# Will this change to a Trainium2 kernel pass its check?

The kernel runs 3 model parts in a row (ast, sdxl, stablelm) on the 8 cores of one Trainium2 chip. It is written with Tile and Bass and kept as a source tree under src/, which a build step joins into one file. The check builds it, runs it in the instruction-level simulator with the race detector on, and compares the outputs with a reference. The source before the change passes.

## The change

~~~diff
--- a/src/common/spreadffn.py
+++ b/src/common/spreadffn.py
@@ -6,24 +6,23 @@
 THIRDS = HALF // 16
 TILES = CORES * TOK // P
 DEPTH = 4
-def share(env, hT, kt, places, busy):
+def share(env, hT, kt, places):
     halves = []
     for a in range(2):
         half = env.net.region(places[a], CORES * kt * HALF).rearrange("p (r f) -> p r f", r=CORES)
         arrival = env.net.gather(half, hT[:, a].rearrange("p k t -> p (k t)"), "R p f -> S p R f")
         halves.append(half.rearrange("p r (k i t) -> p k i r t", k=kt, t=16))
-    keep_warm(env, busy)
     return halves, arrival
-def hidden(env, halves, places, kt, tiles, weights, cols, keys):
+def hidden(env, halves, places, kt, tiles, weights, cols, keys, aside):
     nc, mem = env.nc, env.mem
     hid = mem.tile("hid", [P, tiles, TOK // 16, CORES, 16], BF16)
     banks = [[mem.bank([P, THIRDS, CORES * 16], F32) for _ in weights] for _ in range(DEPTH)]
     gelus = [mem.tile("gelu", [P, THIRDS, CORES * 16], F32) for _ in range(3)]
-    biases = [cols[key] for key in keys]
+    biases, done = [cols[key] for key in keys], []
     with Section(env, "hidden", ("pe", "act", "dve")) as s:
         for n, (a, m) in enumerate((a, m) for a in range(2) for m in range(tiles)):
             if n >= DEPTH:
-                s.dve.wait(nc.tensor, n - DEPTH + 1)
+                s.dve.wait(nc.tensor, done[n - DEPTH])
             for w, ps in zip(weights, banks[n % DEPTH]):
                 for k in range(kt):
                     last = nc.tensor.matmul(ps[:], lhsT=w.at(k, m * P, (m + 1) * P), rhs=halves[a][:, k], start=k == 0, stop=k == kt - 1)
@@ -31,16 +30,17 @@
             (gate, up), gelu = banks[n % DEPTH], gelus[n % 3]
             s.pe.wait(nc.scalar, 2 * n + 1)
             if n >= 3:
-                s.dve.wait(nc.scalar, n - 2)
+                s.dve.wait(nc.scalar, done[n - 3])
             s.act.did(nc.scalar.activation(gelu[:], gate[:], ACT.Gelu_apprx_tanh, bias=biases[0][:, m : m + 1]))
             s.pe.wait(nc.vector, 2 * n + 2)
             s.act.wait(nc.vector, n + 1)
             out = hid[:, m, THIRDS * a : THIRDS * (a + 1)].rearrange("p i s t -> p i (s t)")
-            s.dve.did(nc.vector.scalar_tensor_tensor(out, up[:], biases[1][:, m : m + 1], gelu[:], op0=ALU.add, op1=ALU.mult))
+            done.append(s.dve.did(nc.vector.scalar_tensor_tensor(out, up[:], biases[1][:, m : m + 1], gelu[:], op0=ALU.add, op1=ALU.mult)))
+            aside(n, s)
         s.pe.release(*(env.net.tiles[place] for place in places), *(slot for w in weights for _, _, slot in w.pieces))
         s.dve.release(hid, cols.tile, *(ps for pair in banks for ps in pair), *gelus)
     return hid
-def down(env, x, row, hid, w, blocks, places, out, stats, extra=None, aside=None):
+def down(env, x, row, hid, w, blocks, places, out, stats, extra=None):
     nc, mem, tiles, got = env.nc, env.mem, hid.shape[1], {}
     def product(b):
         n0, n1 = blocks[b]
@@ -59,8 +59,6 @@
             s.pe.release(hid, *(slot for _, _, slot in w.pieces))
         got[b] = env.net.region(places[b], CORES * (n1 - n0), rows=TOK).rearrange("p (r d) -> p r d", r=CORES)
         env.net.scatter(got[b], part[:], "R (S j) i d -> S (i j) R d", j=16)
-        if aside:
-            aside(b)
     def total(b):
         n0, n1 = blocks[b]
         if b == len(blocks) - 1:
--- a/src/schedule.py
+++ b/src/schedule.py
@@ -39,9 +39,9 @@
     y1 = mem.tile("x2", [TOK, LM_D], BF16)
     def at_gates():
         env.net.result("y0", y0[:, :AST_D], outs[0])()
-        lm.scoped(lm.load)
+        lm.scoped(lm.load_rest)
     stats = sdxl.run(
         y0, stats, y1, at_queries=lambda: lm.scoped(lm.tables.build),
-        at_gates=at_gates, aside=lm.aside)
+        next_layer=(lambda: lm.scoped(lm.load_first), at_gates, lambda: lm.scoped(lm.fold_first), lm.aside))
     lm.run(y1, stats, lambda: env.net.result("y1", y1[:, :SDXL_D], outs[1]))
 
--- a/src/sdxl/config.py
+++ b/src/sdxl/config.py
@@ -6,7 +6,7 @@
 MEM_D = 2048
 MEM_KT = MEM_D // 128
 EPS = 1e-5
-ARRIVAL = 34
+ARRIVAL = 22
 MEM_PAIRS = 2
 EIGHTHS = ("core_a", "core_b", "hbm")
 SHARDS = {
--- a/src/sdxl/ffn.py
+++ b/src/sdxl/ffn.py
@@ -1,22 +1,26 @@
 from src.common import acttables, norm, spreadffn
 from src.common.env import BF16, P
 from src.common.norm import Stats
+from src.common.warm import keep_warm
 from src.sdxl.config import ARRIVAL, D, DOWN_BLOCKS, DOWN_CUTS, DOWN_PLACES, EPS, KT, MINE, UP_CUTS
 PLACES = ("r2a", "r2b")
-def run(env, x, stats, cols, row, out, at_gates, aside):
+def run(env, x, stats, cols, row, out, loads, at_gates, waiting, aside):
     env.stream.narrow(env.mem.late_end)
     weights = [env.stream.load(env.ins["sdxl_w_" + n], UP_CUTS) for n in ("gate", "up")]
     w_down = env.stream.load(env.ins["sdxl_w_down"], DOWN_CUTS, run=1)
+    loads()
     hT = env.mem.tile("hT", [P, 2, KT, spreadffn.HALF], BF16)
     norm.to_features(env, x, D, stats, EPS, cols["g_m"], cols["b_m"], hT[:].rearrange("p a k t -> p k a t"))
     acttables.use(env, acttables.GELU)
-    halves, arrival = spreadffn.share(env, hT, KT, PLACES, ARRIVAL)
+    halves, arrival = spreadffn.share(env, hT, KT, PLACES)
     env.stream.hold_for(arrival)
     at_gates()
-    hid = spreadffn.hidden(env, halves, PLACES, KT, MINE // P, weights, cols, ("b_gate", "b_up"))
+    waiting()
+    keep_warm(env, ARRIVAL)
+    hid = spreadffn.hidden(env, halves, PLACES, KT, MINE // P, weights, cols, ("b_gate", "b_up"), aside)
     acttables.use(env, acttables.EXP)
     stats = Stats(env, out.shape[0])
     again = {0: out[:, :480], 1: out[:, 480:768]}
-    spreadffn.down(env, x, row, hid, w_down, DOWN_BLOCKS, DOWN_PLACES, out, stats, lambda b: b in again and stats.add(again[b]), aside)
+    spreadffn.down(env, x, row, hid, w_down, DOWN_BLOCKS, DOWN_PLACES, out, stats, lambda b: b in again and stats.add(again[b]))
     return stats
 
--- a/src/sdxl/layer.py
+++ b/src/sdxl/layer.py
@@ -9,12 +9,12 @@
         self.env = env
         self.cols = Columns(env, small, pick("g_a", "b_a", "g_c", "b_c", "g_m", "b_m"), pick("b_gate", "b_up"))
         self.rows = {n: row(env, small, ins["sdxl_" + n], n) for n in ("b_o", "b_co", "b_down")}
-    def run(self, x, stats, out, at_queries, at_gates, aside):
+    def run(self, x, stats, out, at_queries, next_layer):
         env, cols, rows, self.env.mem.scope = self.env, self.cols, self.rows, "sdxl"
         env.nc.vector.tensor_copy(x[:, AST_D:], x[:, : D - AST_D])
         source = memory.Memory(env)
         x, stats = self_attention.run(env, x, stats, source, cols, rows["b_o"])
         at_queries()
         x, stats = cross_attention.run(env, x, stats, source, cols, rows["b_co"])
-        return ffn.run(env, x, stats, cols, rows["b_down"], out, at_gates, aside)
+        return ffn.run(env, x, stats, cols, rows["b_down"], out, *next_layer)
 
--- a/src/stablelm/config.py
+++ b/src/stablelm/config.py
@@ -14,6 +14,7 @@
 EPS = 1e-6
 TILES = [(0, 128), (128, 256), (256, 320)]
 NEVER = -(2.0**100)
+FOLD_AT = 4
 EIGHTHS = ("core_a", "core_b", "hbm")
 SHARDS = {"stablelm_w_" + n: (None, EIGHTHS) for n in "qkvo"} | {"stablelm_b_" + n: (EIGHTHS,) for n in "qkv"}
 CUTS = [(0, D // 128, 0, MINE)]
--- a/src/stablelm/fold.py
+++ b/src/stablelm/fold.py
@@ -3,7 +3,7 @@
 REST = AGAIN - FULL * KT
 class Folded:
     def __init__(self, env, small):
-        mem, self.env = env.mem, env
+        mem, self.env, self.parts = env.mem, env, []
         self.vectors = mem.tile("g_b", [P, 2, 2, KT], BF16)
         for j, name in enumerate(("stablelm_g_a", "stablelm_b_a")):
             v = env.ins[name]
@@ -12,9 +12,9 @@
             small.add(self.vectors, self.vectors[FULL : FULL + 1, j, 1, :REST], v[SRC + FULL * KT :].unsqueeze(0))
     def clear(self):
         self.env.nc.vector.memset(self.vectors[:], 0.0)
-    def load(self):
-        env, self.parts = self.env, []
-        for n in "qkv":
+    def load(self, names):
+        env = self.env
+        for n in names:
             w = env.ins["stablelm_w_" + n]
             first = env.stream.load(w[:SRC, :], [(0, KT, 0, MINE)])
             again = env.stream.load_again(w[SRC:, :], FULL, KT, MINE)
@@ -24,23 +24,34 @@
         self.gains = mem.tile("gains", [P, 2, KT], F32)
         env.nc.vector.tensor_copy(self.gains[:], self.vectors[:, 0])
         self.tile = mem.tile("folded", [P, 3, KT, MINE], BF16)
-    def fold(self, which):
-        first, again = self.parts[which]
-        for k in range(KT):
-            t = self.env.mem.tile("scaled", [P, MINE], F32)
-            self.env.nc.vector.tensor_scalar(t[:], first.at(k, 0, MINE), self.gains[:, 0, k : k + 1], None, op0=ALU.mult)
-            self.env.nc.vector.scalar_tensor_tensor(
+    def scaled(self):
+        return [self.env.mem.tile("scaled", [P, MINE], F32) for _ in range(3)]
+    def fold(self, which, steps=range(KT), s=None, scaled=None):
+        (first, again), nc = self.parts[which], self.env.nc
+        scaled = scaled or self.scaled()
+        for k in steps:
+            t = scaled[k % 3]
+            last = nc.vector.tensor_scalar(t[:], first.at(k, 0, MINE), self.gains[:, 0, k : k + 1], None, op0=ALU.mult)
+            if s:
+                s.dve.wait(nc.vector, s.dve.did(last))
+            last = nc.vector.scalar_tensor_tensor(
                 self.tile[:, which, k, :], again.at(k, 0, MINE), self.gains[:, 1, k : k + 1], t[:], op0=ALU.mult, op1=ALU.add)
-    def biases(self, cols):
-        env, nc, mem = self.env, self.env.nc, self.env.mem
-        ps, out = mem.bank([P, 3 * PAIRS], F32), mem.tile("bias", [P, 3 * PAIRS], F32)
-        for which, parts in enumerate(self.parts):
-            for m in range(PAIRS):
-                for j, part in enumerate(parts):
-                    for k in range(KT):
-                        nc.tensor.matmul(
-                            ps[:, which * PAIRS + m : which * PAIRS + m + 1], lhsT=part.at(k, m * P, (m + 1) * P), rhs=self.vectors[:, 1, j, k : k + 1],
-                            start=j == 0 and k == 0, stop=j == 1 and k == KT - 1)
-        nc.vector.tensor_tensor(out[:], ps[:], cols, op=ALU.add)
-        return out
+            if s:
+                s.dve.did(last)
+                s.dve.touch(t, self.tile, self.gains, first.pieces[0][2], again.pieces[0][2])
+    def products(self, which):
+        bank = self.env.mem.bank([P, PAIRS], F32)
+        for m in range(PAIRS):
+            for j, part in enumerate(self.parts[which]):
+                for k in range(KT):
+                    self.env.nc.tensor.matmul(
+                        bank[:, m : m + 1], lhsT=part.at(k, m * P, (m + 1) * P), rhs=self.vectors[:, 1, j, k : k + 1],
+                        start=j == 0 and k == 0, stop=j == 1 and k == KT - 1)
+        return bank
+    def biases(self, which, cols):
+        at = slice(which * PAIRS, (which + 1) * PAIRS)
+        if which == 0:
+            self.bias = self.env.mem.tile("bias", [P, 3 * PAIRS], F32)
+        bank = self.products(which)
+        self.env.nc.vector.tensor_tensor(self.bias[:, at], bank[:], cols[:, at], op=ALU.add)
 
--- a/src/stablelm/layer.py
+++ b/src/stablelm/layer.py
@@ -1,6 +1,6 @@
 from src.common.vectors import Columns
 from src.stablelm import attention, enter, qkv
-from src.stablelm.config import CUTS, PAIRS
+from src.stablelm.config import CUTS, FOLD_AT, KT, PAIRS
 from src.stablelm.fold import Folded
 from src.stablelm.out import Output
 from src.stablelm.tables import Tables
@@ -14,23 +14,27 @@
         before, self.env.mem.scope = self.env.mem.scope, "lm"
         work()
         self.env.mem.scope = before
-    def load(self):
-        self.folded.load()
+    def load_first(self):
+        self.folded.load("qk")
+    def load_rest(self):
+        self.folded.load("v")
         self.w_o = self.env.stream.load(self.env.ins["stablelm_w_o"], CUTS, run=PAIRS)
-    def aside(self, b):
-        if b == 0:
-            self.scoped(self.folded.weights)
-        if b < 2:
-            self.scoped(lambda: self.folded.fold(b))
+    def fold_first(self):
+        self.folded.weights()
+        for which in range(2):
+            self.folded.fold(which)
+            self.folded.biases(which, self.cols.tile[:])
+        self.scaled = self.folded.scaled()
+    def aside(self, n, s):
+        if FOLD_AT <= n < FOLD_AT + KT // 2:
+            self.folded.fold(2, range(2 * (n - FOLD_AT), 2 * (n - FOLD_AT) + 2), s, self.scaled)
     def run(self, x, stats, send_y1):
         env, t, self.env.mem.scope = self.env, self.tables, "lm"
         halves, slices = enter.run(env, x, stats)
-        self.folded.fold(2)
         store_y1 = send_y1()
-        self.cols.get("b_q")
-        bias = self.folded.biases(self.cols.tile[:])
-        keep_warm(env, 10)
-        outs = qkv.run(env, self.folded.tile, halves, bias, t)
+        self.folded.biases(2, self.cols.tile[:])
+        keep_warm(env, 4)
+        outs = qkv.run(env, self.folded.tile, halves, self.folded.bias, t)
         store_y1()
         attention.run(env, *outs, t, Output(env, self.w_o, slices, t).tile)
 
--- a/src/stablelm/plan.py
+++ b/src/stablelm/plan.py
@@ -4,7 +4,7 @@
 def buffers():
     setup = "ast1.up"
     table = (
-        ("cols", 4 * 6, 1, "setup", "lm.qkv"), ("packed", 2 * P, 1, "setup", "lm.qkv"), ("bias", 4 * 6, 1, "lm.norm", "lm.qkv"),
+        ("cols", 4 * 6, 1, "setup", "lm.qkv"), ("packed", 2 * P, 1, "setup", "lm.qkv"), ("bias", 4 * 6, 1, "sdxl.gate_up", "lm.qkv"),
         ("g_b", 2 * 4 * KT, 1, "setup", "lm.qkv"), ("gains", 4 * 2 * KT, 1, "sdxl.gate_up", "lm.qkv"),
         ("folded", 2 * 3 * KT * MINE, 1, "sdxl.gate_up", "lm.qkv"), ("scaled", 4 * MINE, 3, "sdxl.gate_up", "lm.qkv"),
         ("pick", 2 * (2 * P + OWN), 1, setup, "lm.attend"), ("swap", 2 * P, 1, setup, "lm.qkv"), ("mask32", 4 * P, 1, setup, "sdxl.norm"), ("mask", 2 * P, 1, setup, "lm.attend"),
~~~

## Review

The change moves the next layer's fold of q and k before the hidden section and that of v into it, and loads the q and k weights earlier. Which files does the source hold, and under which folders?

~~~text
$ wc -l src/*
    1 src/NAME
   13 src/ast/attention.py
   12 src/ast/config.py
   58 src/ast/ffn.py
   28 src/ast/layer.py
   23 src/ast/plan.py
  206 src/build.py
    4 src/common/acttables.py
   54 src/common/arena.py
  124 src/common/attend.py
   18 src/common/consts.py
   34 src/common/crossattend.py
   34 src/common/env.py
   25 src/common/exchange.py
   43 src/common/norm.py
   11 src/common/order.py
   19 src/common/plan.py
   22 src/common/project.py
   65 src/common/qkv.py
   10 src/common/residual.py
   37 src/common/section.py
   44 src/common/selfattention.py
   23 src/common/small.py
   76 src/common/spreadffn.py
   67 src/common/stream.py
   56 src/common/vectors.py
    5 src/common/warm.py
   10 src/main.py
   46 src/schedule.py
   21 src/sdxl/config.py
   14 src/sdxl/cross_attention.py
   21 src/sdxl/ffn.py
   19 src/sdxl/layer.py
   47 src/sdxl/memory.py
   21 src/sdxl/plan.py
   19 src/sdxl/self_attention.py
   59 src/stablelm/attention.py
   19 src/stablelm/config.py
   20 src/stablelm/enter.py
   45 src/stablelm/fold.py
   35 src/stablelm/layer.py
   20 src/stablelm/out.py
   19 src/stablelm/plan.py
   37 src/stablelm/qkv.py
   48 src/stablelm/tables.py
 1632 total
~~~

The listing shows 45 files, among them src/common/section.py with 37 lines, which sets how manual engine sections wait. How do did, wait, touch and release of a Section work, and what does did return?

~~~text
$ cat -n src/common/section.py | sed -n '1,37p'
1	class Steps:
2	    def __init__(self, env, name):
3	        self.env, self.sem, self.count, self.released, self.touched = env, env.semaphore(name), 0, {}, {}
4	    def did(self, instruction):
5	        instruction.then_inc(self.sem, 1)
6	        self.count += 1
7	        return self.count
8	    def mark(self, instruction):
9	        return self, self.did(instruction)
10	    def wait(self, engine, step):
11	        engine.wait_ge(self.sem, step)
12	    def touch(self, *tiles):
13	        self.touched.update({id(tile): (tile, self.count) for tile in tiles})
14	    def release(self, *tiles, at=None):
15	        self.released.setdefault((self.sem, at or self.count), []).extend(tile[:] for tile in tiles)
16	class Section:
17	    def __init__(self, env, name, engines):
18	        self.env, self.name, self.done = env, name, {}
19	        self.steps = {e: Steps(env, e) for e in engines}
20	        for engine, steps in self.steps.items():
21	            setattr(self, engine, steps)
22	    def need(self, engine, mark):
23	        steps, step = mark
24	        if steps in self.steps.values():
25	            steps.wait(engine, step)
26	    def __enter__(self):
27	        self.critical = self.env.tc.tile_critical(name=self.name, done=self.done)
28	        self.critical.__enter__()
29	        return self
30	    def __exit__(self, *error):
31	        for steps in self.steps.values():
32	            for tile, step in steps.touched.values():
33	                steps.release(tile, at=step)
34	            for key, tiles in steps.released.items():
35	                self.done.setdefault(key, []).extend(tiles)
36	            self.done.setdefault((steps.sem, steps.count), [])
37	        return self.critical.__exit__(*error)
~~~

Steps.did returns its count after the increment (lines 4 to 7), and touch records a tile with the current count for release (lines 12 to 13, 31 to 34). The hidden section waits dve counts, bound to n in the old code and to done now; fold writes scaled and folded. How does src/common/stream.py place weight loads into slots, and which order or waits does it set on them?

~~~text
$ cat -n src/common/stream.py | sed -n '1,67p'
1	from src.common.env import BF16, P
2	from src.common.order import after
3	ALIGN = 64
4	class Weight:
5	    def __init__(self, pieces):
6	        self.pieces, self.given = pieces, []
7	    def at(self, k, c0, c1, step=1):
8	        for (k0, k1, n0, n1), view, _ in self.pieces:
9	            if k0 <= k < k1 and n0 <= c0 and c1 <= n1:
10	                return view[:, k - k0, c0 - n0 : c1 - n0 : step]
11	        raise KeyError((k, c0, c1))
12	    def slots(self, c0, c1):
13	        return [slot for (_, _, n0, n1), _, slot in self.pieces if n0 < c1 and c0 < n1]
14	    def finished(self, column):
15	        ready = [slot for (_, _, _, n1), _, slot in self.pieces if n1 <= column and slot not in self.given]
16	        self.given += ready
17	        return ready
18	class Stream:
19	    def __init__(self, env, base, end, in_flight=4):
20	        self.env, self.base, self.end, self.head = env, base, end, base
21	        self.sems = [env.tc.alloc_semaphore("stream%d" % i) for i in range(in_flight)]
22	        self.count, self.gates, self.between = 0, [], {}
23	    def place(self, size):
24	        size = -(-size // ALIGN) * ALIGN
25	        if self.head + size > self.end:
26	            self.head = self.base
27	        at, self.head = self.head, self.head + size
28	        return at
29	    def narrow(self, base):
30	        self.base, self.head = base, max(self.head, base)
31	    def load(self, dram, cuts, run=None):
32	        env, kt = self.env, dram.shape[0] // P
33	        run = run or kt
34	        tiled = dram.rearrange("(r p i) n -> p r i n", p=P, i=run)
35	        pieces = []
36	        for k0, k1, n0, n1 in cuts:
37	            n = (k1 - k0) * (n1 - n0)
38	            slot = env.mem.pool.tile([P, n], BF16, name="w", offset=self.place(2 * n))
39	            view = slot[:].rearrange("p (k n) -> p k n", k=k1 - k0)
40	            if run == kt:
41	                    src = tiled[:, 0, k0:k1, n0:n1]
42	            else:
43	                view = slot[:].rearrange("p (r i n) -> p r i n", i=run, n=n1 - n0)
44	                src = tiled[:, k0 // run : k1 // run, :, n0:n1]
45	            sem = self.sems[self.count % len(self.sems)]
46	            self.count += 1
47	            with env.tc.tile_critical(name="stream", done={(sem, 16): [slot[:]]}):
48	                for marker in self.gates:
49	                    after(env, env.tc.active_crit_inst, marker)
50	                env.nc.sync.dma_start(out=view, in_=src).then_inc(sem, 16)
51	            self.gates = []
52	            if self.count in self.between:
53	                self.between.pop(self.count).issue(env.nc.sync)
54	            pieces.append(((k0, k1, n0, n1), slot[:].rearrange("p (k n) -> p k n", k=k1 - k0), slot))
55	        return Weight(pieces)
56	    def load_again(self, dram, full, kt, n):
57	        env, rest = self.env, dram.shape[0] - full * kt
58	        slot = env.mem.pool.tile([P, kt, n], BF16, name="w", offset=self.place(2 * kt * n))
59	        env.nc.gpsimd.memset(slot[64:], 0.0)
60	        sem = self.sems[self.count % len(self.sems)]
61	        self.count += 1
62	        with env.tc.tile_critical(name="stream", done={(sem, 32): [slot[:]]}):
63	            env.nc.sync.dma_start(out=slot[:full], in_=dram[: full * kt, :].rearrange("(p k) n -> p k n", k=kt)).then_inc(sem, 16)
64	            env.nc.sync.dma_start(out=slot[full : full + 1, :rest, :], in_=dram[full * kt :, :].unsqueeze(0)).then_inc(sem, 16)
65	        return Weight([((0, kt, 0, n), slot[:], slot)])
66	    def hold_for(self, marker):
67	        self.gates.append(marker)
~~~

Stream.place wraps a ring (lines 23 to 28). Hazards so far: ring slots of q, k, v over gate, up, down; bias columns without cols.get. How does src/common/arena.py lay out the buffers, and what does it check for overlaps?

~~~text
$ cat -n src/common/arena.py | sed -n '1,54p'
1	ALIGN = 64
2	BANK = 2048
3	RINGS = {
4	    "one": (0, 1, 2, 3, 4, 5, 6, 7),
5	    "scores": (0, 2), "turned": (4, 5), "mixed": (6, 7),
6	    "second": (4, 5),
7	    "spare": (0, 1, 2, 3),
8	    "cross": (0, 2), "cross_turned": (4, 5), "cross_mixed": (6, 7),
9	    "lm_product": (0, 1, 2, 3, 4, 5), "lm_turn": (6, 7),
10	    "lm_scores": (0, 1), "lm_turned": (2, 3), "lm_mixed": (4, 5), "lm_out": (6, 7),
11	}
12	def place(buffers, stages, late):
13	    at = {name: i for i, name in enumerate(stages)}
14	    placed, offsets, ends = [], {}, []
15	    is_late = lambda key: at[buffers[key][2]] >= at[late]
16	    for key in sorted(buffers, key=lambda key: (is_late(key), -buffers[key][0])):
17	        if is_late(key) and not ends:
18	            ends.append(max(o + n for o, n, _, _ in placed))
19	        size, copies, first, last = buffers[key]
20	        size = -(-size // ALIGN) * ALIGN
21	        born, dies = at[first], at[last]
22	        assert born <= dies, key
23	        offsets[key] = []
24	        for _ in range(copies):
25	            taken = sorted((o, o + n) for o, n, b, d in placed if b <= dies and born <= d)
26	            spot = 0
27	            for lo, hi in taken:
28	                if spot + size <= lo:
29	                    break
30	                spot = max(spot, hi)
31	            placed.append((spot, size, born, dies))
32	            offsets[key].append(spot)
33	    return offsets, ends[0], max(o + n for o, n, _, _ in placed)
34	class Arena:
35	    def __init__(self, stack, tc, buffers, stages, late):
36	        self.offsets, self.early_end, self.late_end = place(buffers, stages, late)
37	        self.limits = {key: entry[0] for key, entry in buffers.items()}
38	        self.turn, self.ring_turn = dict.fromkeys(self.offsets, 0), dict.fromkeys(RINGS, 0)
39	        self.scope = ""
40	        self.pool = stack.enter_context(tc.sbuf_pool(name="arena", bufs=1))
41	        self.psum = stack.enter_context(tc.psum_pool(name="banks", bufs=1))
42	    def tile(self, name, shape, dtype):
43	        key = (self.scope, name) if (self.scope, name) in self.offsets else ("", name)
44	        size = 4 if "32" in str(dtype) else 2
45	        for n in shape[1:]:
46	            size *= n
47	        assert size <= self.limits[key], (key, size, self.limits[key])
48	        spots = self.offsets[key]
49	        self.turn[key] += 1
50	        return self.pool.tile(shape, dtype, name=name, offset=spots[(self.turn[key] - 1) % len(spots)])
51	    def bank(self, shape, dtype, ring="one"):
52	        places = RINGS[ring]
53	        self.ring_turn[ring] += 1
54	        return self.psum.tile(shape, dtype, name=ring, offset=BANK * places[(self.ring_turn[ring] - 1) % len(places)])
~~~

The question on bias columns without cols.get is open. In src/schedule.py, where are the stream, its base and end, and the order of the layers set?

~~~text
$ cat -n src/schedule.py | sed -n '1,46p'
1	from src.ast import layer as ast_layer
2	from src.ast.config import D as AST_D
3	from src.common import acttables, consts, plan
4	from src.common.arena import Arena
5	from src.common.env import BF16, F32, SBUF_BYTES, TOK, Env
6	from src.common.exchange import Net
7	from src.common.small import Small
8	from src.common.stream import Stream
9	from src.sdxl import layer as sdxl_layer
10	from src.sdxl.config import D as SDXL_D
11	from src.stablelm import layer as stablelm_layer
12	from src.stablelm.config import D as LM_D
13	def run(stack, tc, ins, outs):
14	    env = Env(tc, ins, outs)
15	    mem = env.mem = Arena(stack, tc, plan.buffers(), plan.stages(), plan.LATE)
16	    env.stream = Stream(env, mem.early_end, SBUF_BYTES)
17	    env.net = Net(env, stack, plan.REGIONS, plan.RESULTS, plan.EXCHANGES)
18	    stack.enter_context(tc.manual_schedule())
19	    acttables.use(env, acttables.EXP)
20	    first, rest, others = Small(env, "small0"), Small(env, "small1"), Small(env, "small2")
21	    consts.build(env)
22	    x, stats = ast_layer.enter(env)
23	    vectors = ast_layer.Vectors(env, first, rest)
24	    sdxl, lm = sdxl_layer.Layer(env, others), stablelm_layer.Layer(env, others)
25	    asts = [ast_layer.Layer(env, i, vectors) for i in range(2)]
26	    env.stream.between = {1: first, 6: rest} | {11 + i: group for i, group in enumerate(others.split(2))}
27	    lm.folded.clear()
28	    x, stats = asts[0].attention(x, stats)
29	    mem.scope = "ast0"
30	    x, stats = asts[0].ffn(x, stats, mem.tile("x_end", [TOK, AST_D], F32))
31	    x, stats = asts[1].attention(x, stats)
32	    lm.scoped(lm.tables.prepare)
33	    mem.scope = "ast"
34	    y0 = mem.tile("y0", [TOK, SDXL_D], BF16)
35	    for cols in (sdxl.cols, lm.cols):
36	        cols.get(next(iter(cols.at)))
37	    _, stats = asts[1].ffn(x, stats, y0, again=(slice(0, 384), slice(384, 512)))
38	    mem.scope = "lm"
39	    y1 = mem.tile("x2", [TOK, LM_D], BF16)
40	    def at_gates():
41	        env.net.result("y0", y0[:, :AST_D], outs[0])()
42	        lm.scoped(lm.load)
43	    stats = sdxl.run(
44	        y0, stats, y1, at_queries=lambda: lm.scoped(lm.tables.build),
45	        at_gates=at_gates, aside=lm.aside)
46	    lm.run(y1, stats, lambda: env.net.result("y1", y1[:, :SDXL_D], outs[1]))
~~~

Lines 35 and 36 of src/schedule.py call get on sdxl.cols and lm.cols before sdxl.run, so the later cols.get that the change drops is likely not needed. In src/common/env.py, how are semaphores and copies made?

~~~text
$ cat -n src/common/env.py | sed -n '1,34p'
1	from concourse import mybir
2	F32 = mybir.dt.float32
3	BF16 = mybir.dt.bfloat16
4	ALU = mybir.AluOpType
5	ACT = mybir.ActivationFunctionType
6	AXIS = mybir.AxisListType
7	CORES = 8
8	P = 128
9	TOK = 96
10	HEAD = 64
11	SBUF_BYTES = 212736
12	class Env:
13	    def __init__(self, tc, ins, outs):
14	        self.tc, self.nc, self.outs = tc, tc.nc, outs
15	        self.ins = {name: handle[:] for name, handle in ins.items()}
16	        self.ident = None
17	        self.mem = None
18	        self.stream = None
19	        self.net = None
20	        self.epsilons, self.semaphores = {}, {}
21	    def semaphore(self, name):
22	        if name not in self.semaphores:
23	            self.semaphores[name] = self.tc.alloc_semaphore("steps_" + name)
24	        return self.semaphores[name]
25	    def copy(self, out, in_, engine):
26	        if engine == "act":
27	            return self.nc.scalar.copy(out, in_)
28	        return self.nc.vector.tensor_copy(out, in_)
29	    def epsilon(self, eps, t):
30	        if eps not in self.epsilons:
31	            tile = self.mem.tile("eps", [P, 1], F32)
32	            self.nc.vector.memset(tile[:], eps)
33	            self.epsilons[eps] = tile
34	        return self.epsilons[eps][:t, :]
~~~

For the arithmetic of the slots: what do the lines of src/sdxl/config.py say of sizes and cuts?

~~~text
$ grep -rnE . src/sdxl/config.py
1:D = 1280
2:KT = D // 128
3:HEADS = 20
4:HIDDEN = 5120
5:MINE = HIDDEN // 8
6:MEM_D = 2048
7:MEM_KT = MEM_D // 128
8:EPS = 1e-5
9:ARRIVAL = 34
10:MEM_PAIRS = 2
11:EIGHTHS = ("core_a", "core_b", "hbm")
12:SHARDS = {
13:    "sdxl_w_gate": (None, EIGHTHS), "sdxl_b_gate": (EIGHTHS,),
14:    "sdxl_w_up": (None, EIGHTHS), "sdxl_b_up": (EIGHTHS,),
15:    "sdxl_w_down": (EIGHTHS, None),
16:}
17:SQUARE_CUTS = [(k, k + 5, n, n + D // 2) for n in (0, D // 2) for k in (0, 5)]
18:UP_CUTS = [(0, 5, 0, MINE), (5, 10, 0, MINE)]
19:DOWN_CUTS = [(0, 3, 0, D), (3, 5, 0, D)]
20:DOWN_BLOCKS = [(0, 480), (480, 960), (960, 1280)]
21:DOWN_PLACES = ("r0a", "r0b", "r1a")
~~~

What values do KT, MINE, SRC, AGAIN, FULL and PAIRS have in src/stablelm/config.py?

~~~text
$ grep -rnE . src/stablelm/config.py
1:D = 2048
2:SRC = 1280
3:KT = SRC // 128
4:AGAIN = D - SRC
5:FULL = AGAIN // KT
6:OWN = 48
7:SLOTS = 7
8:TOKENS = 320
9:WIDE = SLOTS * OWN
10:HEADS = 4
11:MINE = HEADS * 64
12:PAIRS = HEADS // 2
13:TURN = 8
14:EPS = 1e-6
15:TILES = [(0, 128), (128, 256), (256, 320)]
16:NEVER = -(2.0**100)
17:EIGHTHS = ("core_a", "core_b", "hbm")
18:SHARDS = {"stablelm_w_" + n: (None, EIGHTHS) for n in "qkvo"} | {"stablelm_b_" + n: (EIGHTHS,) for n in "qkv"}
19:CUTS = [(0, D // 128, 0, MINE)]
~~~

The ring order gate, up, down, q, k, v, o stays; v is now read inside hidden. Which stages and common buffers does src/common/plan.py set?

~~~text
$ cat -n src/common/plan.py | sed -n '1,19p'
1	from src.ast import plan as ast_plan
2	from src.common.env import P
3	from src.sdxl import plan as sdxl_plan
4	from src.stablelm import plan as stablelm_plan
5	SHARED = {
6	    "ident": (2 * P, 1), "eps": (64, 2), "ones": (2 * P, 1), "one": (2, 1), "fuel": (2 * 512, 1), "queries": (2 * 10 * 2 * 96, 1), "pT": (2 * 6 * P, 3), "stats": (6 * 4 * 5, 2), "mv": (8, 4), "rstd": (4, 4),
7	    "top": (32, 6), "sums": (32, 4), "inv": (32, 4),
8	}
9	REGIONS = dict.fromkeys(("r0a", "r0b", "r1a", "r1b", "r2a", "r2b"), 7680) | {"r3a": 4608, "r3b": 4608}
10	LATE = "sdxl.gate_up"
11	RESULTS = {"y0": (768, 768), "y1": (768, 1280)}
12	EXCHANGES = 36
13	def stages():
14	    return ["setup", *ast_plan.STAGES, *sdxl_plan.STAGES, *stablelm_plan.STAGES]
15	def buffers():
16	    order = stages()
17	    out = {("", name): (size, copies, order[0], order[-1]) for name, (size, copies) in SHARED.items()}
18	    out |= {("", name): (size, 1, order[0], order[-1]) for name, size in REGIONS.items()}
19	    return out | ast_plan.buffers() | sdxl_plan.buffers() | stablelm_plan.buffers()
~~~

Open hazard: shared bytes of folded, gains, scaled and bias with tiles alive before gate_up. Which lifetimes does src/sdxl/plan.py give?

~~~text
$ cat -n src/sdxl/plan.py | sed -n '1,21p'
1	from src.common.env import CORES, P, TOK
2	from src.sdxl.config import D, KT, MEM_D, MEM_PAIRS, MINE
3	STAGES = ["sdxl." + s for s in ("norm", "qkv", "attend", "out", "cq", "cross", "co", "gate_up", "down")]
4	def buffers():
5	    first_use = "sdxl.attend"
6	    table = (
7	        ("cols", 4 * 70, 1, "setup", "sdxl.gate_up"), ("direct", 2 * 60, 1, "setup", "sdxl.norm"), ("packed", 2 * P, 1, "setup", "sdxl.norm"),
8	        ("b_o", 2 * D, 1, "setup", "sdxl.out"), ("b_co", 2 * D, 1, "setup", "sdxl.co"), ("b_down", 2 * D, 1, "setup", "sdxl.down"),
9	        ("mem_in", 2 * MEM_D, 1, "sdxl.norm", "sdxl.out"), ("memT", 2 * MEM_D, 1, first_use, "sdxl.out"),
10	        ("own_ck", 2 * MEM_PAIRS * P, 1, first_use, "sdxl.cross"), ("own_cv", 2 * MEM_PAIRS * P, 1, first_use, "sdxl.cross"),
11	        ("x_self", 4 * D, 1, "sdxl.out", "sdxl.co"), ("x_cross", 4 * D, 1, "sdxl.co", "sdxl.down"),
12	        ("z", 2 * D, 1, "sdxl.norm", "sdxl.gate_up"), ("hT", 2 * KT * TOK, 1, "sdxl.norm", "sdxl.gate_up"),
13	        ("kT", KT * TOK, 2, "sdxl.qkv", "sdxl.attend"), ("v", D, 2, "sdxl.qkv", "sdxl.attend"),
14	        ("p", 2 * CORES * TOK, 4, "sdxl.attend", "sdxl.attend"), 
15	        ("p8", 2 * 8 * P, 2, "sdxl.cross", "sdxl.cross"), ("pT8", 2 * 8 * TOK, 2, "sdxl.cross", "sdxl.cross"),
16	        ("mix", 2 * D, 1, "sdxl.attend", "sdxl.co"), ("mixT", 2 * KT * TOK, 1, "sdxl.attend", "sdxl.co"),
17	        ("hid", 2 * MINE // P * CORES * TOK, 1, "sdxl.gate_up", "sdxl.down"),
18	        ("gelu", 4 * 4 * TOK, 3, "sdxl.gate_up", "sdxl.gate_up"),
19	        ("part", 2 * 6 * 512, 2, "sdxl.down", "sdxl.down"), 
20	    )
21	    return {("sdxl", name): rest for name, *rest in table}
~~~

Which sizes and lifetimes does src/stablelm/plan.py give, so that the end of the late arena can be computed?

~~~text
$ cat -n src/stablelm/plan.py | sed -n '1,19p'
1	from src.common.env import P, TOK
2	from src.stablelm.config import D, KT, MINE, OWN, PAIRS, SRC, TILES, WIDE
3	STAGES = ["lm." + s for s in ("norm", "qkv", "attend")]
4	def buffers():
5	    setup = "ast1.up"
6	    table = (
7	        ("cols", 4 * 6, 1, "setup", "lm.qkv"), ("packed", 2 * P, 1, "setup", "lm.qkv"), ("bias", 4 * 6, 1, "lm.norm", "lm.qkv"),
8	        ("g_b", 2 * 4 * KT, 1, "setup", "lm.qkv"), ("gains", 4 * 2 * KT, 1, "sdxl.gate_up", "lm.qkv"),
9	        ("folded", 2 * 3 * KT * MINE, 1, "sdxl.gate_up", "lm.qkv"), ("scaled", 4 * MINE, 3, "sdxl.gate_up", "lm.qkv"),
10	        ("pick", 2 * (2 * P + OWN), 1, setup, "lm.attend"), ("swap", 2 * P, 1, setup, "lm.qkv"), ("mask32", 4 * P, 1, setup, "sdxl.norm"), ("mask", 2 * P, 1, setup, "lm.attend"),
11	        ("cosT", 2 * WIDE, 1, setup, "lm.qkv"), ("sinT", 2 * WIDE, 1, setup, "lm.qkv"), ("angles", 128, 1, "setup", "sdxl.norm"), ("wide", 16 * P, 1, setup, "sdxl.cq"),
12	        ("x2", 2 * D, 1, "sdxl.down", "lm.attend"), ("z", 2 * SRC, 1, "lm.norm", "lm.norm"), ("zT", 2 * KT * OWN, 1, "lm.norm", "lm.qkv"),
13	        ("plain", 2 * WIDE, 2, "lm.qkv", "lm.qkv"), ("by_cos", 4 * WIDE, 2, "lm.qkv", "lm.qkv"), ("by_sin", 4 * WIDE, 2, "lm.qkv", "lm.qkv"),
14	        ("qT_rot", 2 * PAIRS * WIDE, 1, "lm.qkv", "lm.attend"), ("kT_rot", 2 * PAIRS * WIDE, 1, "lm.qkv", "lm.attend"),
15	        ("values", 2 * len(TILES) * MINE, 1, "lm.qkv", "lm.attend"),
16	        ("p1", 2 * 320, 3, "lm.attend", "lm.attend"), ("pT1", 2 * len(TILES) * P, 3, "lm.attend", "lm.attend"), ("mix4", 2 * MINE, 2, "lm.attend", "lm.attend"),
17	        ("mixT_own", 2 * PAIRS * P, 3, "lm.attend", "lm.attend"), ("y2_own", 2 * MINE, 3, "lm.attend", "lm.attend"),
18	    )
19	    return {("lm", name): rest for name, *rest in table}
~~~

What buffers does src/ast/plan.py put in the arena, for the placement of late buffers and the early end?

~~~text
$ cat -n src/ast/plan.py | sed -n '1,23p'
1	from src.ast.config import D, HIDDEN, KT, LAYERS
2	from src.common.env import CORES, TOK
3	STAGES = ["ast%d.%s" % (i, s) for i in range(LAYERS) for s in ("norm", "qkv", "attend", "out", "up", "down")]
4	def buffers():
5	    out = {
6	        ("ast", "x_in"): (2 * D, 1, "setup", "ast0.out"), ("ast", "y0"): (2 * 1280, 1, "ast1.down", "sdxl.gate_up"),
7	        ("ast0", "x_end"): (4 * D, 1, "ast0.down", "ast1.out"),
8	        ("ast", "direct"): (2 * 24, 1, "setup", "ast0.norm"), ("ast", "packed"): (2 * 128, 1, "setup", "ast0.norm"), ("ast", "cols"): (4 * 48, 1, "setup", "ast1.qkv"),
9	        ("ast_late", "direct"): (2 * 36, 1, "setup", "ast0.out"), ("ast_late", "packed"): (2 * 128, 1, "setup", "ast0.out"), ("ast_late", "cols"): (4 * 84, 1, "setup", "ast1.down"),
10	        ("ast_late", "b_o"): (4 * D, 1, "setup", "ast1.out"), ("ast_late", "b_down"): (4 * D, 1, "setup", "ast1.down"),
11	    }
12	    for i in range(LAYERS):
13	        s = "ast%d." % i
14	        for name, size, copies, first, last in (
15	            ("z", 2 * D, 1, s + "norm", s + "up"), ("hT", 2 * KT * TOK, 1, s + "norm", s + "up"),
16	            ("kT", KT * TOK, 2, s + "qkv", s + "attend"), ("v", D, 2, s + "qkv", s + "attend"),
17	            ("p", 2 * CORES * TOK, 4, s + "attend", s + "attend"), 
18	            ("mix", 2 * D, 1, s + "attend", s + "out"), ("mixT", 2 * KT * TOK, 1, s + "attend", s + "out"),
19	            ("x_mid", 4 * D, 1, s + "out", s + "down"),
20	            ("hid", 2 * HIDDEN // 128 * TOK, 1, s + "up", s + "down"),
21	        ):
22	            out["ast%d" % i, name] = (size, copies, first, last)
23	    return out
~~~

Hand placement with arena.py gives late_end near 135240. Does the check confirm the ring and count arithmetic?

## Verdict

1. The change folds q and k before hidden and v inside it, where DVE counts no longer equal n.
2. Counts: done[n] is what did returned for the product of n. ACT's wait for gelu reuse and PE's wait for bank reuse take done[n-3] and done[n-4]. DVE adds 10 + 20 = 30.
3. Fold in the raw section: each scaled write is awaited before its read. Reuse comes three steps later, behind the waits of the steps between. n = 4 to 8 cover k = 0 to 9. touch lists scaled, folded, gains and both v slots, so later readers wait.
4. Deadlock, the heaviest risk: v is awaited inside hidden, so its slots must not lie on gate or up. Order in the ring is unchanged: gate to down 38400 bytes, q, k, v 30720, o 8192, together 77312. Hand placement by arena.py gives late_end near 135240, leaving about 77496 of 212736. With gate at the base, v ends 69120 above it. Even a wrap waste of 7680 gives 76800. The placement is computed by hand, not printed.
5. bias now lives from gate_up; columns exist from schedule.py line 36. The kernel likely passes.

Forecast: passes.

## The check

~~~text
tile_stack_ast_sdxl_stablelm.py: 43 modules, 1488 lines
Relative error of output 0 in the simulator: 3.846e-03
Relative error of output 1 in the simulator: 4.673e-03
Relative error of output 2 in the simulator: 4.828e-03
1 passed
~~~

## What the pass rests on

The check passed, relative errors 3.846e-03, 4.673e-03 and 4.828e-03; a pass does not confirm each step of the arithmetic. The choice taken is the count in ACT's wait on DVE before a gelu buffer is reused. Does the race detector report a fault when that count is n - 2 again?

In src/common/spreadffn.py, done[n - 3] makes ACT wait until DVE has read gelu[n % 3] for the product of n - 3. The five fold rounds, n = 4 to 8, add four DVE increments each, so done[5] is 10 and done[6] is 15. With n - 2, ACT waits for 6 at n = 8 and 7 at n = 9. The count 6 is reached by the first fold step after product 4, before product 5 has read its gelu. ACT can then overwrite that buffer, and the kernel should fail with a data race between ACT's write and DVE's read.

~~~diff
--- a/src/common/spreadffn.py
+++ b/src/common/spreadffn.py
@@ -30,7 +30,7 @@
             (gate, up), gelu = banks[n % DEPTH], gelus[n % 3]
             s.pe.wait(nc.scalar, 2 * n + 1)
             if n >= 3:
-                s.dve.wait(nc.scalar, done[n - 3])
+                s.dve.wait(nc.scalar, n - 2)
             s.act.did(nc.scalar.activation(gelu[:], gate[:], ACT.Gelu_apprx_tanh, bias=biases[0][:, m : m + 1]))
             s.pe.wait(nc.vector, 2 * n + 2)
             s.act.wait(nc.vector, n + 1)
~~~

The build should succeed and the run should stop with a RaceCondition on a gelu tile, likely between an ACT activation write at n = 8 or 9 and the DVE scalar_tensor_tensor that reads it for n - 3.

~~~text
tile_stack_ast_sdxl_stablelm.py: 43 modules, 1488 lines
E   concourse.bass_interp.WorkerRaceCondition: Worker process crashed during simulation: 1 (exit code 1), 2 (exit code 1), 3 (exit code 1), 4 (exit code 1), 5 (exit code 1), 6 (exit code 1), 7 (exit code 1), 8 (exit code 1)
E   Worker 1 raised bass_rust.RaceCondition: Single-core race (core 0)
E   WRITE(gelu_4133) without proper synchronization with prior op READ(gelu_4133) which is DVE instruction #274, but this WRITE is only synchronized with DVE instructions through #270.
E   Prior Instruction I-4296 : DVE TensorScalarPtr wait:S[steps_act]>=84 out=[dt.bfloat16@hid_4122_set+384:[[3840, 128], [1, 384]]] in=[dt.float32@one_4126_set:[[384, 128], [1, 384]], dt.float32@cols_1885_set+5:[[70, 128], [1, 1]], dt.float32@gelu_4133_set:[[384, 128], [1, 384]]] op0=AluOpType.add reverse0=False op1=AluOpType.mult reverse1=False apply_transpose=False is_tensor_scalar_addr=False is_scalar_tensor_tensor=True is_tensor_tensor_scan=False negate_second_output=False  update:S[steps_dve]++1 layer=timed_kernel
E   Current Instruction I-4392 : ACT Activation wait:S[steps_dve]>=90 out=[dt.float32@gelu_4133_set:[[384, 128], [1, 384]]] in=[dt.float32@one_4123_set:[[384, 128], [1, 384]], dt.float32@cols_1885_set+3:[[70, 128], [1, 1]], 1, 0] func=ActivationFunctionType.Gelu_apprx_tanh  update:S[steps_act]++1 layer=timed_kernel
E   Prior READ AP: PhysicalAccessPattern(ap=[[384, 128], [1, 384]], offset=0, dtype=dt.float32, dynamic_ap_info=None, memref='gelu_4133', memsetref='gelu_4133_set', shape_register=None, bass_ap=None)
E   Current WRITE AP: PhysicalAccessPattern(ap=[[384, 128], [1, 384]], offset=0, dtype=dt.float32, dynamic_ap_info=None, memref='gelu_4133', memsetref='gelu_4133_set', shape_register=None, bass_ap=None)
E   Shadow view of prior READ:2091
E   Shadow view of current WRITE:2091
E   Prior Instruction Traceback:
E     File "test_sim_stack_ast_sdxl_stablelm.py", line 1161, in test_tile_stack_ast_sdxl_stablelm
E       _rtest()
E     File "test_sim_stack_ast_sdxl_stablelm.py", line 867, in test_tile_stack_ast_sdxl_stablelm
E       _ret = tile_stack_ast_sdxl_stablelm_kernel(tc, ins, outs)
E     File "src/main.py:10, in tile_stack_ast_sdxl_stablelm_kernel
E       schedule__run(stack, tc, ins, outs)
E     File "src/schedule.py:43, in schedule__run
E       stats = sdxl.run(
E     File "src/sdxl/layer.py:19, in run
E       return sdxl_ffn__run(env, x, stats, cols, rows["b_down"], out, *next_layer)
E     File "src/sdxl/ffn.py:20, in sdxl_ffn__run
E       hid = common_spreadffn__hidden(env, halves, sdxl_ffn__PLACES, sdxl_config__KT, sdxl_config__MINE // common_env__P, weights, cols, ("b_gate", "b_up"), aside)
E     File "src/common/spreadffn.py:38, in common_spreadffn__hidden
E       done.append(s.dve.did(nc.vector.scalar_tensor_tensor(out, up[:], biases[1][:, m : m + 1], gelu[:], op0=common_env__ALU.add, op1=common_env__ALU.mult)))
E   Current Instruction Traceback:
E     File "test_sim_stack_ast_sdxl_stablelm.py", line 1161, in test_tile_stack_ast_sdxl_stablelm
E       _rtest()
E     File "test_sim_stack_ast_sdxl_stablelm.py", line 867, in test_tile_stack_ast_sdxl_stablelm
E       _ret = tile_stack_ast_sdxl_stablelm_kernel(tc, ins, outs)
E     File "src/main.py:10, in tile_stack_ast_sdxl_stablelm_kernel
E       schedule__run(stack, tc, ins, outs)
E     File "src/schedule.py:43, in schedule__run
E       stats = sdxl.run(
E     File "src/sdxl/layer.py:19, in run
E       return sdxl_ffn__run(env, x, stats, cols, rows["b_down"], out, *next_layer)
E     File "src/sdxl/ffn.py:20, in sdxl_ffn__run
E       hid = common_spreadffn__hidden(env, halves, sdxl_ffn__PLACES, sdxl_config__KT, sdxl_config__MINE // common_env__P, weights, cols, ("b_gate", "b_up"), aside)
E     File "src/common/spreadffn.py:34, in common_spreadffn__hidden
E       s.act.did(nc.scalar.activation(gelu[:], gate[:], common_env__ACT.Gelu_apprx_tanh, bias=biases[0][:, m : m + 1]))
E   caused by RuntimeError: in instruction I-4392: OpDebugInfo(OpDebugInfoData { op_name: None, tensorizer_id: None, filename: Some("tile_stack_ast_sdxl_stablelm.py"), lineno: Some(990), bass_funcname: Some("common_spreadffn__hidden"), kernel_name: Some("test_tile_stack_ast_sdxl_stablelm:timed_kernel"), 
E   (The other workers' errors are in this exception's `raised`, and on stderr.)
1 failed
~~~

## Why

In src/common/spreadffn.py, hidden's ACT reuses three gelu tiles, and its wait on steps_dve orders each overwrite after DVE's read three products earlier. The change adds fold increments to that semaphore from n = 4 to 8; done[n - 3] holds the count that did returned for that read. With n - 2 in its place, the run raised RaceCondition on gelu_4133: the read was DVE instruction #274, the ACT write was synchronized only through #270. The changed kernel passed. The runs do not isolate PE's wait on done[n - DEPTH], the waits inside fold, or the placement of v's slots. In these runs, gelu reuse held where the awaited count equalled DVE's count after the read of that buffer, and failed where added increments left the awaited count below that.

Read before the verdict: src/common/section.py:1-37, src/common/stream.py:1-67, src/common/arena.py:1-54, src/schedule.py:1-46, src/common/env.py:1-34, src/common/plan.py:1-19, src/sdxl/plan.py:1-21, src/stablelm/plan.py:1-19, src/ast/plan.py:1-23.
